# Will this change to a Trainium2 kernel pass its check?

The kernel runs 3 model parts in a row (stable3, qwenmoe, mobilellm) on the 8 cores of one Trainium2 chip. It is written with Tile and Bass and kept as a source tree under src/, which a build step joins into one file. The check builds it, runs it in the instruction-level simulator with the race detector on, and compares the outputs with a reference. The source before the change passes.

## The change

~~~diff
--- a/src/common/arena.py
+++ b/src/common/arena.py
@@ -16,7 +16,7 @@
     "r4": ([128, 48], F32), "gate4": ([128, 144], F32), "up4": ([128, 144], F32), "silu4": ([128, 144], F32), "hid4": ([128, 3, 48], BF16),
     "part4": ([48, 1152], BF16), "got4": ([48, 8, 144], BF16), "y2": ([48, 144], BF16), "out2": ([48, 1152], BF16),
     "got1": ([96, 2048], BF16), "ht2": ([128, 8, 192], BF16), "gotf": ([48, 8, 144], BF16), "gq": ([48, 1922], BF16),
-    "out0": ([96, 2560], BF16), "out1": ([96, 1152], BF16), "out1b": ([96, 896], BF16),
+    "out0": ([96, 2048], BF16), "out0r": ([96, 512], BF16), "out1": ([96, 1152], BF16), "out1b": ([96, 896], BF16),
 }
 ZONES = {
     "low": {
--- a/src/common/exchange.py
+++ b/src/common/exchange.py
@@ -3,8 +3,8 @@
 from concourse.replica_groups import get_cc_xor_peer_info
 from src.common.kit import CORES, F32
 LANDINGS = {
-    "y0 parts": ("got1",), "h2": ("ht2", "ss2_all"), "y1 parts": ("gotf",), "qkv parts": ("gq",), "row parts": ("got2", "got_o"), "mix": ("mt_all",),
-    "h4": ("h4a", "h4b", "ss_all"), "rest parts": ("got2",), "rows": ("out0", "out1"), "mlp parts": ("got4",), "rest rows": ("out1b",),
+    "y0 parts": ("got1",), "h2": ("ht2", "ss2_all"), "y1 parts": ("gotf",), "qkv parts": ("gq",), "row parts": ("got2",), "mix": ("mt_all",),
+    "h4": ("h4a", "h4b", "ss_all"), "rest parts": ("got2", "got_o"), "rows": ("out0", "out1"), "mlp parts": ("got4",), "rest rows": ("out1b", "out0r"),
     "y2 rows": ("out2",),
 }
 class Exchange:
--- a/src/mobilellm/mlp.py
+++ b/src/mobilellm/mlp.py
@@ -51,7 +51,7 @@
 def run(kit):
     mem = kit.mem
     with section(kit, "mo_mlp") as sec:
-        warm(kit, SPARE, 8)
+        warm(kit, SPARE, 3)
         spread = sums(kit, scale(kit))
         hid = hidden(kit, spread)
         warm(kit, SPARE, 1)
--- a/src/qwenmoe/layer.py
+++ b/src/qwenmoe/layer.py
@@ -21,7 +21,7 @@
             hid.append(shown)
         done = down.matmuls(kit, "a", DOWN_A, A, hid[1:])
         shown = down.store(kit, DOWN_A, A, done, mem["part2"])
-        warm(kit, 7, 2)
+        warm(kit, 7, 12)
         ends(sec, shown, *(mem[t] for t in ("ht2", "silu2", "tmp2", "hid2", "gates", "part2", "place", "y0", "gain2", "tab16",
                                           "tab32", "gs2", "ss2_all", "var2", "r2_own", "r2_cols", "minus_half")), *mem.bank)
 def rest(kit, some):
--- a/src/schedule.py
+++ b/src/schedule.py
@@ -17,8 +17,8 @@
 def loads(ins):
     b = qwenmoe_config.loads_down(ins, "b", qwenmoe_config.B)
     return (stable3_config.loads(ins) + qwenmoe_config.loads_in(ins) + qwenmoe_config.loads_down(ins, "a", qwenmoe_config.A)
-            + stable3_rest.loads(ins) + mobilellm_config.loads_project(ins) + mobilellm_config.loads_past(ins, "k") + b[:1]
-            + mobilellm_config.loads_past(ins, "v") + b[1:3] + mobilellm_config.loads_out(ins) + b[3:] + mobilellm_config.loads_mlp(ins))
+            + mobilellm_config.loads_project(ins) + mobilellm_config.loads_past(ins, "k") + b[:1] + mobilellm_config.loads_past(ins, "v")
+            + b[1:3] + mobilellm_config.loads_out(ins) + b[3:] + stable3_rest.loads(ins) + mobilellm_config.loads_mlp(ins))
 def run(tc, ins, outs):
     kit = Kit(tc, ins, outs)
     mem = kit.mem = Arena(kit.nc)
@@ -38,7 +38,6 @@
     x.at("h2").slots_to_all(mem["ht2"], mem["h2t"], mem["ss2_all"], mem["ss2_row"])
     qwenmoe.run(kit, "qw_down_b0")
     x.at("y1 parts").features_to_owners(mem["gotf"], mem["part2"], MINE)
-    stable3_rest.run(kit)
 def third_layer(kit, mem, x):
     nc, outs = kit.nc, kit.outs
     project.run(kit, "mo_up")
@@ -46,25 +45,26 @@
     keys.run(kit)
     qwenmoe.rest(kit, (0,))
     attend.run(kit)
-    x.at("row parts").rows_to_owners((mem["got2"], mem["part2"], 0, 1152), (mem["got_o"], mem["part_o"], 0, 512))
+    x.at("row parts").rows_to_owners((mem["got2"], mem["part2"], 0, 1152))
     x.at("mix").slots_to_all(mem["mt_all"], mem["mt"])
     qwenmoe.rest(kit, (1, 2))
     outputs.rows(kit, "y1a", "got2", 0, 3, 384, 1)
-    outputs.rows(kit, "y0r", "got_o", 0, 1, 512, 7)
     out.run(kit, "mo_down")
     x.at("h4").mine_to_all(mem["h4a"], mem["h4b"], mem["pay"], mem["ss_row"], mem["ss_all"])
     qwenmoe.rest(kit, (3,))
+    stable3_rest.run(kit)
     mlp.run(kit)
-    x.at("rest parts").rows_to_owners((mem["got2"], mem["part2"], 1152, 2048))
-    x.at("rows").to_rank0(row_pieces(mem["out0"], mem["y0"], 4, 512) + row_pieces(mem["out0"], mem["y0r"], 1, 512, 2048)
-                          + row_pieces(mem["out1"], mem["y1a"], 3, 384))
+    x.at("rest parts").rows_to_owners((mem["got2"], mem["part2"], 1152, 2048), (mem["got_o"], mem["part_o"], 0, 512))
+    x.at("rows").to_rank0(row_pieces(mem["out0"], mem["y0"], 4, 512) + row_pieces(mem["out1"], mem["y1a"], 3, 384))
     x.at("mlp parts").features_to_owners(mem["got4"], mem["part4"], MINE)
-    nc.sync.dma_start(out=outs[0][:, :], in_=mem["out0"][:])
+    nc.sync.dma_start(out=outs[0][:, 0:2048], in_=mem["out0"][:])
     nc.sync.dma_start(out=outs[1][:, 0:1152], in_=mem["out1"][:])
     outputs.rows(kit, "y1b", "got2", 1152, 2, 448, 6)
-    x.at("rest rows").to_rank0(row_pieces(mem["out1b"], mem["y1b"], 2, 448))
+    outputs.rows(kit, "y0r", "got_o", 0, 1, 512, 5)
+    x.at("rest rows").to_rank0(row_pieces(mem["out1b"], mem["y1b"], 2, 448) + row_pieces(mem["out0r"], mem["y0r"], 1, 512))
     finish.run(kit)
     x.at("y2 rows").to_rank0(mine_pieces(mem["out2"], mem["y2"], MINE))
     nc.sync.dma_start(out=outs[1][:, 1152:], in_=mem["out1b"][:])
+    nc.sync.dma_start(out=outs[0][:, 2048:], in_=mem["out0r"][:])
     nc.sync.dma_start(out=outs[2][:, :], in_=mem["out2"][:])
 
--- a/src/stable3/layer.py
+++ b/src/stable3/layer.py
@@ -16,7 +16,7 @@
         vectors.load(kit)
         std = norm.stats(kit)
         vectors.made(kit)
-        for name in ("out0", "out1", "out1b", "out2"):
+        for name in ("out0", "out0r", "out1", "out1b", "out2"):
             sec.ends(pool, pool.inc(nc.gpsimd.memset(mem[name][:], 0.0)), mem[name])
         vec = norm.gains(kit)
         ready = norm.features(kit, std, vec)
--- a/src/stable3/rest.py
+++ b/src/stable3/rest.py
@@ -2,7 +2,6 @@
 from src.common.lines import section
 from src.common.products import along
 from src.common.stream import Load
-from src.common.warm import warm
 from src.stable3.config import HID, MAIN
 BANK = 3
 def loads(ins):
@@ -19,6 +18,5 @@
             mms = along(kit, [ps], mem["hid1"][:HID[i], i, :], [w[:HID[i], i, :]], False, i == 6)
         stream.free(mms[-1], "st_rest")
         shown = deal(kit, [(freed, stream.count_of("st_rest"), mem["part_o"][:], ps)])
-        warm(kit, 0, 7)
-        ends(sec, shown, mem["x_all"], mem["hid1"], mem["tab16"], mem["gain2"], mem["part_o"], mem.bank[0], mem.bank[BANK])
+        ends(sec, shown, mem["x_all"], mem["hid1"], mem["tab16"], mem["part_o"], mem.bank[BANK])
 
~~~

## Review

The diff moves stable3_rest.run to just before mlp.run, moves its weight load later, and adds a tile out0r. The first question is where the tiles x_all, hid1, part_o, got_o, y0r and out0r are named in src/.

~~~text
$ grep -rnE '"(x_all|hid1|part_o|got_o|y0r|out0|out0r|out1b)"' src
src/stable3/down.py:7:        along(kit, [mem.bank[b][:96, :]], kit.c16["eighth"][:96, 0:96], [mem["x_all"][:, 512 * n:512 * n + 512]], True, False)
src/stable3/down.py:14:            mms = along(kit, [mem.bank[b][:96, :] for b in DOWN], mem["hid1"][:HID[i], i, :],
src/stable3/norm.py:26:    x, st = kit.mem["x_all"], kit.mem["stat"]
src/stable3/norm.py:38:    x, z, st, ht, vec = mem["x_all"], mem["z1"], mem["stat"], mem["ht1"], mem["vec1f"]
src/stable3/layer.py:8:        kit.x_ready = lines["xin"].inc(nc.sync.dma_start(out=mem["x_all"][:], in_=kit.ins["stable3_x"][:, :]), 16)
src/stable3/layer.py:19:        for name in ("out0", "out1", "out1b", "out2"):
src/stable3/layer.py:30:            for name in ("x_all", "stat", "z1", "ht1", "silu1", "hid1", "part1", "tab16", "tab32", "vec_in", "vec1f", "minus_half"):
src/stable3/rest.py:17:        along(kit, [ps], kit.c16["eighth"][:96, 0:96], [mem["x_all"][:, MAIN:]], True, False)
src/stable3/rest.py:19:            mms = along(kit, [ps], mem["hid1"][:HID[i], i, :], [w[:HID[i], i, :]], False, i == 6)
src/stable3/rest.py:21:        shown = deal(kit, [(freed, stream.count_of("st_rest"), mem["part_o"][:], ps)])
src/stable3/rest.py:23:        ends(sec, shown, mem["x_all"], mem["hid1"], mem["tab16"], mem["gain2"], mem["part_o"], mem.bank[0], mem.bank[BANK])
src/stable3/gate_up.py:33:    s, hid, out = mem["silu1"], mem["hid1"], []
src/schedule.py:49:    x.at("row parts").rows_to_owners((mem["got2"], mem["part2"], 0, 1152), (mem["got_o"], mem["part_o"], 0, 512))
src/schedule.py:53:    outputs.rows(kit, "y0r", "got_o", 0, 1, 512, 7)
src/schedule.py:59:    x.at("rows").to_rank0(row_pieces(mem["out0"], mem["y0"], 4, 512) + row_pieces(mem["out0"], mem["y0r"], 1, 512, 2048)
src/schedule.py:62:    nc.sync.dma_start(out=outs[0][:, :], in_=mem["out0"][:])
src/schedule.py:65:    x.at("rest rows").to_rank0(row_pieces(mem["out1b"], mem["y1b"], 2, 448))
src/schedule.py:68:    nc.sync.dma_start(out=outs[1][:, 1152:], in_=mem["out1b"][:])
src/common/arena.py:6:    "stat": ([128, 64], F32), "x_all": ([96, 2560], BF16), "vec_in": ([10, 512], BF16), "rows": ([4, 864], BF16), "gates_in": ([96, 3], BF16), "vec1f": ([128, 2, 20], F32),
src/common/arena.py:7:    "hid1": ([128, 7, 96], BF16), "y0": ([128, 512], BF16), "gain2": ([128, 512], BF16), "gates": ([128, 4, 96], F32), "ss2_row": ([1, 12], F32),
src/common/arena.py:9:    "hid2": ([128, 12, 96], BF16), "part2": ([96, 2048], BF16), "part_o": ([96, 512], BF16),
src/common/arena.py:10:    "got2": ([96, 2048], BF16), "got_o": ([96, 512], BF16), "y1a": ([96, 384], BF16), "y1b": ([64, 448], BF16), "y0r": ([32, 512], BF16),
src/common/arena.py:19:    "out0": ([96, 2560], BF16), "out1": ([96, 1152], BF16), "out1b": ([96, 896], BF16),
src/common/exchange.py:6:    "y0 parts": ("got1",), "h2": ("ht2", "ss2_all"), "y1 parts": ("gotf",), "qkv parts": ("gq",), "row parts": ("got2", "got_o"), "mix": ("mt_all",),
src/common/exchange.py:7:    "h4": ("h4a", "h4b", "ss_all"), "rest parts": ("got2",), "rows": ("out0", "out1"), "mlp parts": ("got4",), "rest rows": ("out1b",),
~~~

Shapes are in src/common/arena.py lines 6 to 19: x_all, hid1, part_o and the outs are named there, but offsets were not shown. Where in arena.py are x_all, hid1, part_o, got_o and out0r placed, and which tiles share their bytes?

~~~text
$ cat -n src/common/arena.py | sed -n '1,80p'
1	from contextlib import ExitStack
2	from src.common.consts import WIDTH
3	from src.common.kit import BF16, F32
4	FIXED = {
5	    "tab32": ([128, WIDTH], F32), "tab16": ([128, WIDTH], BF16), "place": ([128, 4, 96], BF16), "minus_half": ([128, 12], F32),
6	    "stat": ([128, 64], F32), "x_all": ([96, 2560], BF16), "vec_in": ([10, 512], BF16), "rows": ([4, 864], BF16), "gates_in": ([96, 3], BF16), "vec1f": ([128, 2, 20], F32),
7	    "hid1": ([128, 7, 96], BF16), "y0": ([128, 512], BF16), "gain2": ([128, 512], BF16), "gates": ([128, 4, 96], F32), "ss2_row": ([1, 12], F32),
8	    "ss2_all": ([8, 12], F32), "var2": ([8, 12], F32), "r2_own": ([8, 12], F32),
9	    "hid2": ([128, 12, 96], BF16), "part2": ([96, 2048], BF16), "part_o": ([96, 512], BF16),
10	    "got2": ([96, 2048], BF16), "got_o": ([96, 512], BF16), "y1a": ([96, 384], BF16), "y1b": ([64, 448], BF16), "y0r": ([32, 512], BF16),
11	    "xt": ([128, 2, 48], BF16), "xg": ([128, 2, 48], BF16), "sq3": ([128, 2, 48], F32), "ga": ([128, 2], F32), "turn": ([128, 128], BF16),
12	    "gm": ([128, 2], F32), "qk": ([128, 384], BF16), "v_new": ([32, 384], BF16), "qt": ([128, 3, 4, 6], BF16),
13	    "p": ([108, 193], F32), "pb": ([108, 193], BF16), "pt": ([96, 2, 108], BF16), "dg": ([108, 108], BF16), "pn": ([6, 108], BF16),
14	    "mt": ([128, 9, 6], BF16), "mt_all": ([128, 8, 54], BF16), "x2": ([128, 2, 48], F32), "sq4": ([128, 2, 48], F32), "pay": ([128, 2, 48], BF16),
15	    "ss_row": ([1, 48], F32), "ss_all": ([8, 48], F32), "h4a": ([128, 8, 48], BF16), "h4b": ([128, 48], BF16), "rdiag": ([48, 48], F32),
16	    "r4": ([128, 48], F32), "gate4": ([128, 144], F32), "up4": ([128, 144], F32), "silu4": ([128, 144], F32), "hid4": ([128, 3, 48], BF16),
17	    "part4": ([48, 1152], BF16), "got4": ([48, 8, 144], BF16), "y2": ([48, 144], BF16), "out2": ([48, 1152], BF16),
18	    "got1": ([96, 2048], BF16), "ht2": ([128, 8, 192], BF16), "gotf": ([48, 8, 144], BF16), "gq": ([48, 1922], BF16),
19	    "out0": ([96, 2560], BF16), "out1": ([96, 1152], BF16), "out1b": ([96, 896], BF16),
20	}
21	ZONES = {
22	    "low": {
23	        "z1": (0, [96, 2560], BF16), "ht1": (5120, [128, 20, 96], BF16), "silu1": (8960, [128, 672], F32), "part1": (11648, [96, 2048], BF16),
24	        "kt": (0, [128, 18, 194], BF16), "sparse": (7008, [128, 18 * 134], BF16), "pq": (11840, [48, 1922], BF16), 
25	    },
26	    "high": {
27	        "h2": (0, [128, 512], BF16), "h2t": (1024, [128, 16, 12], BF16), "turn_parts": (1408, [128, 2, 128], F32), "sq2": (2432, [128, 512], F32),
28	        "place32": (4480, [128, 4, 96], F32),
29	        "silu2": (0, [128, 2, 288], F32), "tmp2": (2304, [128, 288], F32),
30	        "gs2": (3456, [128, 288], F32), "r2_cols": (4608, [8, 96], F32),
31	    },
32	}
33	RING = 111 * 1024
34	def size_of(shape, dtype):
35	    n = 4 if dtype == F32 else 2
36	    for d in shape[1:]:
37	        n *= d
38	    return -(-n // 32) * 32
39	class Arena:
40	    def __init__(self, nc):
41	        self.nc, self.stack, self.t = nc, ExitStack(), {}
42	        self.start = -(-nc.sbuf_base // 32) * 32
43	        at = 0
44	        for name, (shape, dtype) in FIXED.items():
45	            self.put(name, shape, dtype, at)
46	            at += size_of(shape, dtype)
47	        for uses in ZONES.values():
48	            for name, (offset, shape, dtype) in uses.items():
49	                self.put(name, shape, dtype, at + offset)
50	            at += max(offset + size_of(shape, dtype) for offset, shape, dtype in uses.values())
51	        self.ring_at = at
52	        self.total = at + RING
53	        self.fence = self.stack.enter_context(nc.sbuf_tensor("arena", [128, self.total // 2], BF16))
54	        self.bank = [self.stack.enter_context(nc.psum_tensor(f"bank{i}", [128, 512], F32)) for i in range(8)]
55	    def put(self, name, shape, dtype, at):
56	        self.t[name] = self.nc.alloc_sbuf_tensor_at(name, shape, dtype, offset=self.start + at)
57	        return self.t[name]
58	    def __getitem__(self, name):
59	        return self.t[name]
~~~

In arena.py lines 4 to 46, each FIXED name has its own bytes; out0 and out0r together use 4096 + 1024 = 5120, the old size of out0. The open memory hazard is the weight ring of RING bytes, line 33, since the load of st_rest moves. The import of Load in src/stable3/rest.py leads to src/common/stream.py; how does it order a load, a free and a reuse?

~~~text
$ cat -n src/common/stream.py | sed -n '1,75p'
1	from dataclasses import dataclass, field
2	from src.common.arena import RING, size_of
3	from src.common.kit import BF16
4	from src.common.lines import Line
5	SEMS = 16
6	@dataclass
7	class Load:
8	    name: str
9	    shape: list
10	    pieces: object
11	    tensor: object = None
12	    ready: int = 0
13	    line: object = None
14	    after: int = -1
15	    dmas: list = field(default_factory=list)
16	class Stream:
17	    def __init__(self, kit, loads):
18	        self.kit, self.loads, self.issued, self.released = kit, loads, 0, 0
19	        self.by_name = {ld.name: ld for ld in loads}
20	        self.lines = [Line(kit.tc, f"load{i}") for i in range(SEMS)]
21	        for line in self.lines:
22	            kit.lines[line.name] = line
23	        self.freed = kit.lines["freed"] = Line(kit.tc, "freed")
24	        self.plan()
25	    def plan(self):
26	        at, spans, counts = 0, [], [0] * SEMS
27	        for i, ld in enumerate(self.loads):
28	            n = size_of(ld.shape, BF16)
29	            if at + n > RING:
30	                at = 0
31	            ld.tensor = self.kit.mem.put(f"w{i}", ld.shape, BF16, self.kit.mem.ring_at + at)
32	            ld.after = max([i - SEMS] + [k for k, (a, b) in enumerate(spans) if a < at + n and at < b])
33	            spans.append((at, at + n))
34	            at += n
35	            ld.line, ld.dmas = self.lines[i % SEMS], ld.pieces(ld.tensor)
36	            counts[i % SEMS] += 16 * len(ld.dmas)
37	            ld.ready = counts[i % SEMS]
38	        for i in range(1, len(self.loads)):
39	            self.loads[i].after = max(self.loads[i].after, self.loads[i - 1].after)
40	    def issue(self, upto, hold=None):
41	        sync = self.kit.nc.sync
42	        if hold:
43	            hold[0].wait(sync, hold[1])
44	        last = self.loads.index(self.by_name[upto])
45	        while self.issued <= last:
46	            ld = self.loads[self.issued]
47	            if ld.after >= 0:
48	                self.freed.wait(sync, ld.after + 1)
49	            for dst, src in ld.dmas:
50	                count = ld.line.inc(sync.dma_start(out=dst, in_=src), 16)
51	            assert count == ld.ready
52	            self.issued += 1
53	    def wait(self, engine, name):
54	        ld = self.by_name[name]
55	        ld.line.wait(engine, ld.ready)
56	        return ld.tensor
57	    def free(self, inst, name):
58	        assert self.loads[self.released].name == name, (name, self.loads[self.released].name)
59	        self.released += 1
60	        self.freed.inc(inst)
61	    def count_of(self, name):
62	        return self.loads.index(self.by_name[name]) + 1
63	    def begin(self):
64	        self.first = self.released, self.issued
65	    def ends(self, sec):
66	        for i in range(self.first[0], self.released):
67	            sec.ends(self.freed, i + 1, self.loads[i].tensor)
68	        for ld in self.loads[max(self.released, self.first[1]):self.issued]:
69	            sec.ends(ld.line, ld.ready, ld.tensor)
~~~

Stream.plan, stream.py lines 25 to 39, recomputes offsets, after and ready from the list order, and free asserts that order at line 58. Issue, lines 40 to 52, blocks the sync engine on freed. Hazards so far: an issue of mlp loads that waits for a later free, got2 and got_o landing counts, and bank 3 reuse. From the diff, what order of runs and issue calls does src/schedule.py have?

~~~text
$ cat -n src/schedule.py | sed -n '1,71p'
1	from concourse.engine_type import EngineType
2	from src.common import consts, outputs, vectors
3	from src.common.arena import Arena
4	from src.common.exchange import Exchange, mine_pieces, row_pieces
5	from src.common.kit import Kit
6	from src.common.lines import Line
7	from src.common.stream import Stream
8	from src.mobilellm import attend, finish, keys, mlp, out, project
9	from src.mobilellm import config as mobilellm_config
10	from src.mobilellm.config import MINE
11	from src.qwenmoe import config as qwenmoe_config
12	from src.qwenmoe import head
13	from src.qwenmoe import layer as qwenmoe
14	from src.stable3 import config as stable3_config
15	from src.stable3 import layer as stable3
16	from src.stable3 import rest as stable3_rest
17	def loads(ins):
18	    b = qwenmoe_config.loads_down(ins, "b", qwenmoe_config.B)
19	    return (stable3_config.loads(ins) + qwenmoe_config.loads_in(ins) + qwenmoe_config.loads_down(ins, "a", qwenmoe_config.A)
20	            + stable3_rest.loads(ins) + mobilellm_config.loads_project(ins) + mobilellm_config.loads_past(ins, "k") + b[:1]
21	            + mobilellm_config.loads_past(ins, "v") + b[1:3] + mobilellm_config.loads_out(ins) + b[3:] + mobilellm_config.loads_mlp(ins))
22	def run(tc, ins, outs):
23	    kit = Kit(tc, ins, outs)
24	    mem = kit.mem = Arena(kit.nc)
25	    kit.lines = {name: Line(tc, name) for name in ("xin", "tab", "vin", "small", "place", "pe", "act", "dve", "pool")}
26	    with mem.stack, tc.manual_schedule(engines={EngineType.Pool, EngineType.SP}), Exchange(kit) as x:
27	        kit.stream = Stream(kit, loads(ins))
28	        consts.embed(kit)
29	        first_layer(kit, mem, x)
30	        second_layer(kit, mem, x)
31	        third_layer(kit, mem, x)
32	def first_layer(kit, mem, x):
33	    stable3.run(kit, "qw_up31")
34	    x.at("y0 parts").rows_to_owners((mem["got1"], mem["part1"], 0, 2048))
35	def second_layer(kit, mem, x):
36	    vectors.spread(kit)
37	    head.run(kit)
38	    x.at("h2").slots_to_all(mem["ht2"], mem["h2t"], mem["ss2_all"], mem["ss2_row"])
39	    qwenmoe.run(kit, "qw_down_b0")
40	    x.at("y1 parts").features_to_owners(mem["gotf"], mem["part2"], MINE)
41	    stable3_rest.run(kit)
42	def third_layer(kit, mem, x):
43	    nc, outs = kit.nc, kit.outs
44	    project.run(kit, "mo_up")
45	    x.at("qkv parts").sequences_to_owners(mem["gq"], mem["pq"])
46	    keys.run(kit)
47	    qwenmoe.rest(kit, (0,))
48	    attend.run(kit)
49	    x.at("row parts").rows_to_owners((mem["got2"], mem["part2"], 0, 1152), (mem["got_o"], mem["part_o"], 0, 512))
50	    x.at("mix").slots_to_all(mem["mt_all"], mem["mt"])
51	    qwenmoe.rest(kit, (1, 2))
52	    outputs.rows(kit, "y1a", "got2", 0, 3, 384, 1)
53	    outputs.rows(kit, "y0r", "got_o", 0, 1, 512, 7)
54	    out.run(kit, "mo_down")
55	    x.at("h4").mine_to_all(mem["h4a"], mem["h4b"], mem["pay"], mem["ss_row"], mem["ss_all"])
56	    qwenmoe.rest(kit, (3,))
57	    mlp.run(kit)
58	    x.at("rest parts").rows_to_owners((mem["got2"], mem["part2"], 1152, 2048))
59	    x.at("rows").to_rank0(row_pieces(mem["out0"], mem["y0"], 4, 512) + row_pieces(mem["out0"], mem["y0r"], 1, 512, 2048)
60	                          + row_pieces(mem["out1"], mem["y1a"], 3, 384))
61	    x.at("mlp parts").features_to_owners(mem["got4"], mem["part4"], MINE)
62	    nc.sync.dma_start(out=outs[0][:, :], in_=mem["out0"][:])
63	    nc.sync.dma_start(out=outs[1][:, 0:1152], in_=mem["out1"][:])
64	    outputs.rows(kit, "y1b", "got2", 1152, 2, 448, 6)
65	    x.at("rest rows").to_rank0(row_pieces(mem["out1b"], mem["y1b"], 2, 448))
66	    finish.run(kit)
67	    x.at("y2 rows").to_rank0(mine_pieces(mem["out2"], mem["y2"], MINE))
68	    nc.sync.dma_start(out=outs[1][:, 1152:], in_=mem["out1b"][:])
69	    nc.sync.dma_start(out=outs[2][:, :], in_=mem["out2"][:])
~~~

Lines 41 and 44 to 58 of schedule.py show the runs: project.run takes mo_up, out.run takes mo_down, and the diff moves the part_o block to rest parts, the second stage that lands in got2. Open: the counts and buffers in an exchange, and part_o's new place. The diff's LANDINGS lies in src/common/exchange.py; which counts and engines send, wait and guard reuse of a landing?

~~~text
$ cat -n src/common/exchange.py | sed -n '1,80p'
1	import concourse.bass as bass
2	from concourse.engine_type import EngineType
3	from concourse.replica_groups import get_cc_xor_peer_info
4	from src.common.kit import CORES, F32
5	LANDINGS = {
6	    "y0 parts": ("got1",), "h2": ("ht2", "ss2_all"), "y1 parts": ("gotf",), "qkv parts": ("gq",), "row parts": ("got2", "got_o"), "mix": ("mt_all",),
7	    "h4": ("h4a", "h4b", "ss_all"), "rest parts": ("got2",), "rows": ("out0", "out1"), "mlp parts": ("got4",), "rest rows": ("out1b",),
8	    "y2 rows": ("out2",),
9	}
10	class Exchange:
11	    def __init__(self, kit):
12	        self.kit, self.mem = kit, kit.mem
13	        names = dict.fromkeys(t for ts in LANDINGS.values() for t in ts)
14	        self.opened = kit.tc.collective(replica_groups=[list(range(CORES))], shared_outs=[kit.mem[t][:] for t in names], sems=len(LANDINGS))
15	    def __enter__(self):
16	        self.cc = self.opened.__enter__()
17	        self.sem = dict(zip(LANDINGS, self.cc.sems))
18	        return self
19	    def __exit__(self, *what):
20	        return self.opened.__exit__(*what)
21	    def at(self, name):
22	        self.came, self.tensors = self.sem[name], [self.mem[t] for t in LANDINGS[name]]
23	        return self
24	    def broadcast(self, dst, src, **pattern):
25	        return self.cc.remote_dma_broadcast_einops(dst, src, remote_sem=self.came, **pattern)
26	    def expect(self, count):
27	        self.cc.wait_inc(self.came, count, acquire=[t[:] for t in self.tensors])
28	    def rows_to_owners(self, *blocks):
29	        n = 0
30	        for dst, src, a, b in blocks:
31	            for half in range(2):
32	                rows = slice(48 * half, 48 * half + 48)
33	                n += self.broadcast(dst[rows, a:b], src[rows, a:b], rearrange="R (S t) n -> S (R t) n", sizes={"t": 6})
34	        self.expect(n)
35	    def features_to_owners(self, dst, src, width):
36	        self.expect(self.broadcast(dst[:], src[0:48, 0:CORES * width], rearrange="R q (S n) -> S q R n", sizes={"n": width}))
37	    def sequences_to_owners(self, dst, src):
38	        self.expect(self.broadcast(dst[:].bitcast(F32), src[:].bitcast(F32), rearrange="R (S t) n -> S (R t) n", sizes={"t": 6}))
39	    def slots_to_all(self, dst, src, rows=None, row=None):
40	        flat = src[:] if len(src.shape) == 2 else src[:].rearrange("p k t -> p (k t)")
41	        n = self.broadcast(dst[:], flat, repeat="R p f -> S p R f")
42	        if row is not None:
43	            n += self.broadcast(rows[:], row[:], repeat="R o f -> S (R o) f")
44	        self.expect(n)
45	    def mine_to_all(self, slots, stack, pay, row, rows):
46	        n = self.broadcast(slots[:], pay[:, 0, :], repeat="R p f -> S p R f")
47	        n += self.broadcast(stack[:], pay[:16, 1, :], repeat="R q f -> S (R q) f")
48	        n += self.broadcast(rows[:], row[:], repeat="R o f -> S (R o) f")
49	        self.expect(n)
50	    def to_rank0(self, pieces):
51	        for arm in self.kit.tc.SwitchCoreId([EngineType.Pool], n=128):
52	            rank = arm.logical % CORES
53	            peer = get_cc_xor_peer_info(arm.logical, rank, node_id_4=arm.node_id_4)
54	            to = {"rid": peer.peer_routing_id, "pnc": peer.peer_pid, "write_sem": self.came.sem}
55	            moves = [([bass.Src(src)], [bass.Dst(place(rank), **to)]) for place, src in pieces]
56	            engines = [e for e in range(16) if peer.peer_dma_mask >> e & 1]
57	            hands = [moves[i::len(engines)] for i in range(min(len(engines), len(moves)))]
58	            self.cc.remote_dma_fused([bass.RemoteDMATransfer(pieces=hand, dma_engine_mask=1 << e) for e, hand in zip(engines, hands)])
59	            if rank == 0:
60	                come = [get_cc_xor_peer_info(arm.logical + r, r, node_id_4=arm.node_id_4).peer_dma_mask for r in range(CORES)]
61	                self.expect(sum(min(bin(m).count("1"), len(moves)) for m in come))
62	def row_pieces(out, src, blocks, width, first=0):
63	    def place(half, n):
64	        return lambda r: out[48 * half + 6 * r:48 * half + 6 * r + 6, first + width * n:first + width * n + width]
65	    return [(place(half, n), src[32 * n + 6 * half:32 * n + 6 * half + 6, 0:width]) for n in range(blocks) for half in range(2)]
66	def mine_pieces(out, src, width):
67	    def place(n):
68	        return lambda r: out[6 * n:6 * n + 6, width * r:width * r + width]
69	    return [(place(n), src[6 * n:6 * n + 6, :]) for n in range(CORES)]
~~~

Exchange gives each stage its own semaphore, exchange.py line 17, adds both blocks' counts at lines 29 to 34, and acquires the LANDINGS tensors, so got_o in rest parts and out0r in rest rows follow the changed table. Open: what the moved section itself issues, waits for and frees. From the diff hunk, what does src/stable3/rest.py wait for and which tiles does it end?

~~~text
$ cat -n src/stable3/rest.py | sed -n '1,40p'
1	from src.common.evacuate import deal, ends
2	from src.common.lines import section
3	from src.common.products import along
4	from src.common.stream import Load
5	from src.common.warm import warm
6	from src.stable3.config import HID, MAIN
7	BANK = 3
8	def loads(ins):
9	    wd = ins["stable3_w_down"]
10	    src = wd[0:768, MAIN:].rearrange("(k p) n -> p k n", p=128)
11	    return [Load("st_rest", [128, 7, 512], lambda t: [(t[:, 0:6, :], src), (t[:96, 6, :], wd[768:864, MAIN:])])]
12	def run(kit):
13	    nc, mem, freed, stream = kit.nc, kit.mem, kit.lines["freed"], kit.stream
14	    with section(kit, "st_rest") as sec:
15	        w = stream.wait(nc.tensor, "st_rest")
16	        ps = mem.bank[BANK][:96, :]
17	        along(kit, [ps], kit.c16["eighth"][:96, 0:96], [mem["x_all"][:, MAIN:]], True, False)
18	        for i in range(7):
19	            mms = along(kit, [ps], mem["hid1"][:HID[i], i, :], [w[:HID[i], i, :]], False, i == 6)
20	        stream.free(mms[-1], "st_rest")
21	        shown = deal(kit, [(freed, stream.count_of("st_rest"), mem["part_o"][:], ps)])
22	        warm(kit, 0, 7)
23	        ends(sec, shown, mem["x_all"], mem["hid1"], mem["tab16"], mem["gain2"], mem["part_o"], mem.bank[0], mem.bank[BANK])
~~~

rest.py lines 15 to 23 wait for st_rest, fill mem.bank[3], free the load and wait on freed at count_of before part_o is written; no issue stands there. Open: what a section guards, and the count that freed reaches. The import in line 2 leads to src/common/lines.py; how do inc, wait and section order outside accesses?

~~~text
$ cat -n src/common/lines.py | sed -n '1,70p'
1	from contextlib import contextmanager
2	class Line:
3	    def __init__(self, tc, name):
4	        self.sem = tc.alloc_semaphore(name)
5	        self.name = name
6	        self.total = 0
7	        self.entry = 0
8	    def inc(self, inst, n=1):
9	        inst.then_inc(self.sem, n)
10	        self.total += n
11	        return self.total
12	    def wait(self, engine, count):
13	        engine.wait_ge(self.sem, max(0, count - self.entry))
14	class Section:
15	    def __init__(self):
16	        self.done = {}
17	    def ends(self, line, count, *tensors):
18	        self.done.setdefault((line.sem, count - line.entry), []).extend(t[:] for t in tensors)
19	@contextmanager
20	def section(kit, name):
21	    for line in kit.lines.values():
22	        line.entry = line.total
23	    kit.stream.begin()
24	    sec = Section()
25	    with kit.tc.tile_critical(name=name, done=sec.done):
26	        yield sec
27	        kit.stream.ends(sec)
28	        for line in kit.lines.values():
29	            if line.total > line.entry:
30	                sec.done.setdefault((line.sem, line.total - line.entry), [])
~~~

lines.py lines 12 to 30: a wait is counted from the section's entry, and line 27 with stream.py 68 hands Tile the loads issued in the section and still held at its end. So an issue in one section that waits for a free of a later section would block the sync engine. From Load and issue in stream.py: which shapes do the loads have, and where are issue and free called?

~~~text
$ grep -rnE 'Load\(|\.issue\(|\.free\(|^(HID|MAIN|A|B|MINE|DOWN_A|DOWN_B|FF|UP|CUT|PARTS|SPLIT|[A-Z_0-9]+(, [A-Z_0-9]+)*) = |def loads' src
src/qwenmoe/down.py:36:        stream.free(mm, load)
src/qwenmoe/experts.py:4:PARTS = ((128, 0, 192), (96, 192, 288))
src/qwenmoe/experts.py:19:            stream.free(mm, load)
src/qwenmoe/config.py:2:D, F = 2048, 352
src/qwenmoe/config.py:3:EXPERTS = 4
src/qwenmoe/config.py:4:J = 2
src/qwenmoe/config.py:5:TILES = 16
src/qwenmoe/config.py:6:CHUNKS = TILES // J
src/qwenmoe/config.py:7:HID = [128, 128, 96]
src/qwenmoe/config.py:8:FOLD, SUM, FLIP = (0, 1), 2, (3, 4)
src/qwenmoe/config.py:9:SCALE = 7
src/qwenmoe/config.py:10:GATE, UP = (0, 2), (1, 3)
src/qwenmoe/config.py:11:HALVES = 2
src/qwenmoe/config.py:12:STEP = CHUNKS // HALVES
src/qwenmoe/config.py:13:A = [(0, 384), (384, 384), (768, 384)]
src/qwenmoe/config.py:14:B = [(1152, 448), (1600, 448)]
src/qwenmoe/config.py:15:DOWN_A, DOWN_B = (4, 5, 6), (5, 6)
src/qwenmoe/config.py:18:def loads_in(ins):
src/qwenmoe/config.py:25:                out.append(Load(f"qw_{name}{e}{h}", [128, STEP, J * F], lambda t, src=src: [(t[:], src)]))
src/qwenmoe/config.py:27:def loads_down(ins, part, cols):
src/qwenmoe/config.py:36:        out.append(Load(f"qw_down_{part}{e}", [128, 3, end - first], pieces))
src/qwenmoe/layer.py:11:        kit.stream.issue(upto)
src/stable3/down.py:16:        stream.free(mms[-1], f"st_down{d}")
src/stable3/config.py:2:D, F = 2560, 864
src/stable3/config.py:3:CHUNKS, J = 5, 4
src/stable3/config.py:4:TILES = CHUNKS * J
src/stable3/config.py:5:HID = [128] * 6 + [96]
src/stable3/config.py:6:GATE, UP = (0, 1), (2, 3)
src/stable3/config.py:7:FLIP = (4, 5, 6, 7)
src/stable3/config.py:8:VEC = 0
src/stable3/config.py:9:DOWN = (4, 5, 6, 7)
src/stable3/config.py:10:MAIN = 2048
src/stable3/config.py:11:DOWN_LOADS = [(0, 1), (2, 3), (4,), (5,), (6,)]
src/stable3/config.py:12:def loads(ins):
src/stable3/config.py:17:            out.append(Load(f"st_{name}{c}", [128, J * F], lambda t, w=w: [(t[:], w)]))
src/stable3/config.py:22:        out.append(Load(f"st_down{d}", [rows, len(tiles), MAIN], lambda t, src=src: [(t[:], src)]))
src/stable3/layer.py:15:        kit.stream.issue("st_down4")
src/stable3/layer.py:28:        kit.stream.issue(upto)
src/stable3/rest.py:7:BANK = 3
src/stable3/rest.py:8:def loads(ins):
(105 lines in all)
~~~

The printed lines give free calls in src/qwenmoe/down.py line 36 and src/stable3/down.py line 16 and issues in two layer.py files; they did not reach the src/mobilellm part, so the shapes of its loads are still open. schedule.py line 9 imports src/mobilellm/config.py; which loads, in which order and size, follow st_rest and precede mo_down?

~~~text
$ cat -n src/mobilellm/config.py | sed -n '1,75p'
1	from src.common.stream import Load
2	D, MINE = 1152, 144
3	SEQ, GROUPS, HEADS, E = 6, 6, 3, 64
4	PAIRS = SEQ * GROUPS // 2
5	PITCH = 134
6	KEYS = 193
7	NEW = 96
8	TILES = 9
9	HID = 3
10	ROWS_MINE = [(0, 128), (128, 16)]
11	PROJECT = (0, 1, 2, 3, 4)
12	XT, SQ = 7, 7
13	SPARE = 4
14	KEY_FLIP = (0, 1)
15	QK, V, SS, FLIP, ROT, SCORES, MIX, PN = (0, 3), 1, 2, 4, 7, 0, 2, 1
16	def loads_project(ins):
17	    def pieces(t):
18	        out = []
19	        for i, (first, rows) in enumerate(ROWS_MINE):
20	            at = 0
21	            for name, width in (("q", D), ("k", 384), ("v", 384)):
22	                out.append((t[:rows, i, at:at + width], ins[f"mobilellm_w_{name}"][first:first + rows, :]))
23	                at += width
24	        return out
25	    return [Load("mo_qkv", [128, 2, 1920], pieces)]
26	def loads_past(ins, name):
27	    src = ins[f"mobilellm_{name}_past"].rearrange("b g (p h) e -> p (b g) (h e)", h=2)
28	    return [Load(f"mo_{name}", [96, 36, 128], lambda t: [(t[:], src)])]
29	def loads_out(ins):
30	    src = ins["mobilellm_w_o"].rearrange("(k p) n -> p k n", p=128)
31	    return [Load("mo_o", [128, TILES, MINE], lambda t: [(t[:], src)])]
32	def loads_mlp(ins):
33	    out = []
34	    for name in ("gate", "up"):
35	        w = ins[f"mobilellm_w_{name}"].rearrange("(r f) n -> r f n", f=MINE)
36	        main, rest = w[:, 0:128].rearrange("r p n -> p r n"), w[:, 128:MINE]
37	        out.append(Load(f"mo_{name}", [128, TILES, 384], lambda t, main=main, rest=rest: [(t[:, 0:8, :], main), (t[:, 8, :], rest)]))
38	    wd = ins["mobilellm_w_down"].rearrange("(k p) n -> p k n", p=128)
39	    return out + [Load("mo_down", [128, HID, D], lambda t: [(t[:], wd)])]
~~~

config.py lines 16 to 39 give the sizes. With the new order mo_qkv wraps to 0, b3 ends at 44832 + 5376 = 50208, so st_rest would take 50208 to 57376 and mo_down 71200 to 78112, likely over qw_in loads alone. Open: issue targets, bank 3 beside mlp, and bank 5. From project.run, out.run and mlp.run in schedule.py: which banks, issues and frees stand in src/mobilellm?

~~~text
$ grep -rnE 'issue\(|upto|free\(|warm\(|bank\[|bank,|section\(|ends\(|BANK' src/mobilellm
src/mobilellm/queries.py:13:        mm = fold(kit, mem.bank[b], sel, [gq[:, 384 * c + 192 * half:384 * c + 192 * half + 192] for c in range(4)], 192)
src/mobilellm/queries.py:14:        jobs.append((pe, pe.inc(mm), qk[:, 192 * half:192 * half + 192], mem.bank[b][:, 0:192]))
src/mobilellm/queries.py:16:    nc.tensor.matmul(mem.bank[SS][:32, 0:1], lhsT=kit.c32["fold6"][:48, 0:32], rhs=squares, start=True, stop=True)
src/mobilellm/queries.py:17:    summed = pe.inc(nc.tensor.matmul(mem.bank[SS][:108, 1:2], lhsT=kit.c32["rows18"][:48, :], rhs=squares, start=True, stop=True))
src/mobilellm/queries.py:18:    v_folded = pe.inc(nc.tensor.matmul(mem.bank[V][0:32, 0:384], lhsT=sel, rhs=gq[:, 1536:1920], start=True, stop=True))
src/mobilellm/queries.py:23:    inv_root(kit, st[:108, 47:48], mem.bank[SS][:108, 1:2], st[:108, 45:46], 1152)
src/mobilellm/queries.py:24:    return inv_root(kit, st[:32, 46:47], mem.bank[SS][:32, 0:1], st[:32, 44:45], 1152)
src/mobilellm/queries.py:32:    warm(kit, ROT, 1)
src/mobilellm/queries.py:35:    turned = pe.inc(nc.tensor.matmul(mem.bank[ROT][:, 0:72], lhsT=mem["turn"][:], rhs=mem["qt"][:].rearrange("p j c b -> p (j c b)"),
src/mobilellm/queries.py:37:    warm(kit, SCORES, 2)
src/mobilellm/queries.py:38:    rot = mem.bank[ROT][:, 0:72].rearrange("p (j c b) -> p j c b", j=3, c=4)
src/mobilellm/queries.py:53:    kit.lines["act"].inc(nc.scalar.activation(out=mem["v_new"][:], in_=mem.bank[V][0:32, 0:384], func=ACT.Copy, scale=st[0:32, 46:47]))
src/mobilellm/mlp.py:13:    total = pe.inc(nc.tensor.matmul(mem.bank[SUM][:48, 0:1], lhsT=mem["ss_all"][:], rhs=kit.c32["ones"][:8, 0:1], start=True, stop=True))
src/mobilellm/mlp.py:15:    rooted = inv_root(kit, st[:48, 51:52], mem.bank[SUM][:48, 0:1], st[:48, 50:51], D)
src/mobilellm/mlp.py:25:                mm = across(kit, [Spot(mem.bank[b], 128, 48 * m, 48)], [w[:, k, 128 * m:128 * m + 128]], h, k == 0, k == TILES - 1)
src/mobilellm/mlp.py:26:        stream.free(mm, f"mo_{name}")
src/mobilellm/mlp.py:29:            spread = kit.lines["pe"].inc(nc.tensor.matmul(mem.bank[SCALE][:, 0:48], lhsT=kit.c32["ones"][:48, :], rhs=mem["rdiag"][:],
src/mobilellm/mlp.py:34:    [(_, at)] = deal(kit, [(kit.lines["pe"], spread, mem["r4"][:], mem.bank[SCALE][:, 0:48])])
src/mobilellm/mlp.py:36:    scaled = [times(kit, mem[f"{name}4"][:].rearrange("p (m t) -> p m t", m=HID), mem.bank[b][:, 0:144].rearrange("p (m t) -> p m t", m=HID), r3,
src/mobilellm/mlp.py:47:            mms = along(kit, [mem.bank[b][:48, 0:384]], mem["hid4"][:, m, :], [w[:, m, 384 * c:384 * c + 384]], m == 0, m == HID - 1)
src/mobilellm/mlp.py:49:    stream.free(mms[-1], "mo_down")
src/mobilellm/mlp.py:53:    with section(kit, "mo_mlp") as sec:
src/mobilellm/mlp.py:54:        warm(kit, SPARE, 8)
src/mobilellm/mlp.py:57:        warm(kit, SPARE, 1)
src/mobilellm/mlp.py:59:        shown = deal(kit, [(*at, mem["part4"][:, 384 * c:384 * c + 384], mem.bank[DOWN[c]][:48, 0:384]) for c, at in enumerate(done)])
src/mobilellm/mlp.py:61:        ends(sec, shown, *(mem[t] for t in names), *(mem.bank[b] for b in (GATE, UP, SUM, SCALE, *DOWN)))
src/mobilellm/project.py:12:            mm = nc.tensor.matmul(mem.bank[XT][:rows, 64 * i:64 * i + 48], lhsT=mem["gotf"][:, r, first:first + rows],
src/mobilellm/project.py:17:        op = nc.vector.tensor_copy(out=xt[:rows, i, :], in_=mem.bank[XT][:rows, 64 * i:64 * i + 48])
src/mobilellm/project.py:34:                mms = along(kit, [mem.bank[SQ][:48, 0:1]], mem["sq3"][:rows, i, :], [kit.c32["ones"][:rows, 0:1]], i == 0, i == 1)
src/mobilellm/project.py:40:            mms = along(kit, [mem.bank[b][:48, 0:384]], mem["xg"][:rows, i, :], [rhs], i == 0, i == 1)
src/mobilellm/project.py:42:    stream.free(mms[-1], "mo_qkv")
src/mobilellm/project.py:44:def run(kit, upto):
src/mobilellm/project.py:47:    with section(kit, "mo_project") as sec:
src/mobilellm/project.py:49:        stream.issue(upto, hold=(kit.lines["pe"], folded))
src/mobilellm/project.py:50:        warm(kit, SPARE, 3)
src/mobilellm/project.py:52:        jobs = [(*at, pq[:, 384 * c:384 * c + 384], mem.bank[b][:48, 0:384]) for c, (at, b) in enumerate(zip(done, PROJECT))]
src/mobilellm/project.py:54:        shown += deal(kit, [(*sums, pq[:, 1920:1922].bitcast(F32), mem.bank[SQ][:48, 0:1])])
src/mobilellm/project.py:56:        ends(sec, shown, *(mem[t] for t in ("gotf", "xt", "xg", "sq3", "pq", "ga", "gain2", "tab16", "tab32")),
src/mobilellm/project.py:57:             *(mem.bank[b] for b in (*PROJECT, XT)))
src/mobilellm/finish.py:6:    with section(kit, "mo_finish") as sec:
(68 lines in all)
~~~

mlp.py lines 26 and 49 free gate, up and down; project.py lines 42 and 49 free mo_qkv and issue with a hold on pe; out.run's lines fell outside the 40 shown. Open: bank 5 for y0r, whose old call used bank 7, and the part that got_o plays. schedule.py imports src/common/outputs.py; which banks and sections does rows use?

~~~text
$ cat -n src/common/outputs.py | sed -n '1,50p'
1	from src.common.evacuate import deal, ends
2	from src.common.lines import section
3	from src.common.products import fold
4	def rows(kit, name, got, first, blocks, width, bank):
5	    mem, pe = kit.mem, kit.lines["pe"]
6	    with section(kit, f"rows_{name}") as sec:
7	        ps = mem.bank[bank]
8	        mm = fold(kit, ps, kit.c16["fold12"][:96, :], [mem[got][:, first + width * n:first + width * n + width] for n in range(blocks)], width)
9	        shown = deal(kit, [(pe, pe.inc(mm), mem[name][:], ps[:32 * blocks, 0:width])])
10	        ends(sec, shown, mem[name], mem[got], mem["tab16"], ps)
~~~

outputs.py lines 6 to 10 put rows in its own section with one bank, so y0r in bank 5 ends through a section of its own. Open: the pool count that the extra out0r memset raises, the readers and writers of gain2, now dropped from rest.py line 23, and what warm does. Which lines in src/ use pool and gain2, issue loads or define warm?

~~~text
$ grep -rnE 'pool\b|gain2"\]|issue\(|def warm|^(GATE|UP|SUM|SCALE|.*DOWN).* = \(?[0-9(]' src
src/qwenmoe/config.py:9:SCALE = 7
src/qwenmoe/config.py:10:GATE, UP = (0, 2), (1, 3)
src/qwenmoe/config.py:15:DOWN_A, DOWN_B = (4, 5, 6), (5, 6)
src/qwenmoe/layer.py:10:            sec.ends(lines["pool"], lines["pool"].inc(nc.gpsimd.memset(mem[name][:], 0.0)), mem[name])
src/qwenmoe/layer.py:11:        kit.stream.issue(upto)
src/qwenmoe/head.py:21:        gained = dve.inc(nc.vector.tensor_tensor(out=h[:], in0=y0[:], in1=mem["gain2"][:], op=ALU.mult))
src/qwenmoe/scale.py:6:    mem, pool = kit.mem, kit.lines["pool"]
src/qwenmoe/scale.py:10:    return times(kit, *spread, own, (pool, rooted))
src/stable3/norm.py:40:    kit.lines["pool"].wait(nc.vector, std)
src/stable3/config.py:6:GATE, UP = (0, 1), (2, 3)
src/stable3/config.py:9:DOWN = (4, 5, 6, 7)
src/stable3/layer.py:13:        pool = lines["pool"]
src/stable3/layer.py:14:        pool.wait(nc.gpsimd, pool.inc(nc.gpsimd.memset(mem["minus_half"][:], -0.5)))
src/stable3/layer.py:15:        kit.stream.issue("st_down4")
src/stable3/layer.py:20:            sec.ends(pool, pool.inc(nc.gpsimd.memset(mem[name][:], 0.0)), mem[name])
src/stable3/layer.py:28:        kit.stream.issue(upto)
src/stable3/layer.py:37:            sec.ends(pool, pool.total, mem[name])
src/stable3/rest.py:23:        ends(sec, shown, mem["x_all"], mem["hid1"], mem["tab16"], mem["gain2"], mem["part_o"], mem.bank[0], mem.bank[BANK])
src/mobilellm/queries.py:48:    nc, mem, st, pool = kit.nc, kit.mem, kit.mem["stat"], kit.lines["pool"]
src/mobilellm/queries.py:49:    pool.wait(nc.vector, rooted)
src/mobilellm/queries.py:51:    pool.wait(nc.scalar, rooted)
src/mobilellm/mlp.py:9:GATE, UP, SUM, SCALE, DOWN = 0, 1, 2, 3, (4, 7, 2)
src/mobilellm/mlp.py:12:    pe, dve, pool = (kit.lines[n] for n in ("pe", "dve", "pool"))
src/mobilellm/mlp.py:16:    pool.wait(nc.vector, rooted)
src/mobilellm/project.py:49:        stream.issue(upto, hold=(kit.lines["pe"], folded))
src/mobilellm/finish.py:3:SUM = 0
src/mobilellm/out.py:17:                    stream.issue(upto, hold=(pe, pe.inc(mm)))
src/schedule.py:25:    kit.lines = {name: Line(tc, name) for name in ("xin", "tab", "vin", "small", "place", "pe", "act", "dve", "pool")}
src/common/warm.py:1:def warm(kit, bank, count):
src/common/warm.py:3:        kit.nc.tensor.matmul(kit.mem.bank[bank][:], lhsT=kit.c16["ident"], rhs=kit.mem["gain2"][:], start=True, stop=True)
src/common/stream.py:40:    def issue(self, upto, hold=None):
src/common/rms.py:3:    nc, dve, pool = kit.nc, kit.lines["dve"], kit.lines["pool"]
src/common/rms.py:7:    return pool.inc(nc.gpsimd.tensor_tensor(out=out, in0=scratch, in1=kit.mem["minus_half"][:rows, 0:cols], op=ALU.pow))
src/common/vectors.py:19:    nc, mem, pool = kit.nc, kit.mem, kit.lines["pool"]
src/common/vectors.py:21:        pool.inc(nc.gpsimd.memset(ap, 1.0))
src/common/vectors.py:22:    pool.wait(nc.gpsimd, pool.inc(nc.gpsimd.memset(mem["place32"][:], 0.0)))
src/common/vectors.py:29:    pe, act, dve, pool = (lines[n] for n in ("pe", "act", "dve", "pool"))
src/common/vectors.py:45:        act.inc(nc.scalar.copy(out=mem["gain2"][:], in_=bank[SPREAD][:]))
~~~

warm.py line 3 reads gain2, so dropping gain2 and bank 0 from the ends of rest.py matches its dropped warm. The pool count stays open in part: stable3/layer.py line 20 takes the returned total, and the pool waits shown take a named count (norm.py 40) or the total that inc returns (stable3/layer.py 14). mlp.py line 9 gives banks 0, 1, 2, 3, 4, 7. Does the changed kernel pass the check?

## Verdict

1. The change moves st_rest behind b3, sends part_o with rest parts, splits out0 and alters warm counts.
2. Ring: 106496 + 7680 = 114176 exceeds 113664, so mo_qkv wraps to 0. st_rest takes 50208 to 57376, over qw_in loads 25 to 27; gate, up and down end at 64288, 71200 and 78112. Their after values reach 27, 28, 29 and 30, by overlap and i - 16 (stream.py 32). These are qw_in loads, likely freed in qwenmoe.run before project.run issues (project.py 49), so sync should not block.
3. Free order: schedule runs b3, rest, mlp, as the new list; the assert at stream.py 58 holds. count_of in rest.py 21 follows the list.
4. Load to use: st_rest is issued with mo_up and handed to Tile by lines.py 27 and stream.py 68.
5. Bank 3: rest and mlp SCALE share it; rest.py 23 ends it. Bank 5 of y0r is ended by outputs.py 10.
6. Exchange: got_o and out0r are in the changed LANDINGS; exchange.py 29 to 34 and 61 recompute counts. out0 plus out0r keep 5120 bytes.
7. warm reads gain2 (warm.py 3), so the dropped ends fit.
8. The ring weighs most and comes out clean. Open, weighed as small: the inside of tile_critical and the qwenmoe section's tail with twelve warms.

Forecast: passes.

## The check

~~~text
tile_stack_stable3_qwenmoe_mobilellm.py: 38 modules, 1341 lines
Relative error of output 0 in the simulator: 3.066e-03
Relative error of output 1 in the simulator: 4.715e-03
Relative error of output 2 in the simulator: 6.189e-03
1 passed
~~~

## What the pass rests on

The check passed, with relative errors from 3.066e-03 to 6.189e-03. The moved section rests on its wait on freed at count_of in src/stable3/rest.py, a number that follows the load list. rest.py imports deal from src/common/evacuate.py; which engine waits on which line there before it reads the bank?

~~~text
$ grep -rnE . src/common/evacuate.py
1:def deal(kit, jobs, order="dve act"):
2:    nc = kit.nc
3:    engines = {"dve": (nc.vector, nc.vector.tensor_copy), "act": (nc.scalar, nc.scalar.copy)}
4:    names, out = order.split(), []
5:    for i, (line, count, dst, src) in enumerate(jobs):
6:        name = names[i % len(names)]
7:        eng, copy = engines[name]
8:        line.wait(eng, count)
9:        out.append((kit.lines[name], kit.lines[name].inc(copy(out=dst, in_=src))))
10:    return out
11:def ends(sec, shown, *tensors):
12:    last = {}
13:    for line, count in shown:
14:        last[line] = max(count, last.get(line, 0))
15:    for line, count in last.items():
16:        for t in tensors:
17:            sec.ends(line, count, t)
~~~

Which lines in src/ name count_of, and how often does each occur?

~~~text
$ grep -rnE count_of src
src/qwenmoe/down.py:35:                done += [(pe, pe.inc(mm))] if i < len(cols) - 1 else [(kit.lines["freed"], stream.count_of(load))]
src/qwenmoe/experts.py:33:    scaled_g = times_rows(gs, g, 3, [(dve, scaled), (dve, tmp_read), (freed, stream.count_of(f"qw_gate{e}1"))])
src/qwenmoe/experts.py:37:    waits = [(act, silued), (freed, stream.count_of(f"qw_up{e}1"))]
src/stable3/down.py:17:    return [(pe, pe.inc(mm)) for mm in mms[:3]] + [(kit.lines["freed"], stream.count_of("st_down4"))]
src/stable3/rest.py:20:        shown = deal(kit, [(freed, stream.count_of("st_rest"), mem["part_o"][:], ps)])
src/stable3/gate_up.py:37:        ready = silu(kit, part, mem.bank[GATE[bank]][:rows, cols], freed, stream.count_of("st_gate4"))
src/stable3/gate_up.py:38:        up = (kit.lines["pe"], up_done) if bank == 0 else (freed, stream.count_of("st_up4"))
src/mobilellm/mlp.py:37:                    (dve, at), (freed, stream.count_of(f"mo_{name}"))) for name, b in (("gate", GATE), ("up", UP))]
src/mobilellm/mlp.py:48:        done.append((pe, pe.inc(mms[-1])) if c < 2 else (kit.lines["freed"], stream.count_of("mo_down")))
src/mobilellm/project.py:41:        done.append((pe, pe.inc(mms[-1])) if c < 4 else (kit.lines["freed"], stream.count_of("mo_qkv")))
src/mobilellm/attend.py:26:    done, out = (kit.lines["freed"], stream.count_of("mo_v")), []
src/mobilellm/out.py:19:        freed.wait(nc.vector, stream.count_of("mo_o"))
src/mobilellm/keys.py:23:                done = (kit.lines["freed"], stream.count_of("mo_k"))
src/common/stream.py:61:    def count_of(self, name):
~~~

evacuate.py line 8 makes the DVE wait for the given count before line 9 copies the bank, and rest.py line 20 of the changed kernel holds the sole count_of for st_rest. In the old list st_rest stood at index 35, so its count was 36. Does the kernel fail when that old number stays while the section moves?

The wait on freed at stream.count_of("st_rest") keeps the DVE copy from bank 3 to part_o behind the last matmul of the section. The count follows the load list: index 43 now, so 44, with 43 loads freed at entry, and lines.py line 13 waits for 44 - 43 = 1. With the old position's 36 the same line gives max(0, 36 - 43) = 0, so the DVE waits for nothing from the matmuls. It should read bank 3 while the tensor engine accumulates there, and the race detector should likely report it.

~~~diff
--- a/src/stable3/rest.py
+++ b/src/stable3/rest.py
@@ -17,6 +17,6 @@
         for i in range(7):
             mms = along(kit, [ps], mem["hid1"][:HID[i], i, :], [w[:HID[i], i, :]], False, i == 6)
         stream.free(mms[-1], "st_rest")
-        shown = deal(kit, [(freed, stream.count_of("st_rest"), mem["part_o"][:], ps)])
+        shown = deal(kit, [(freed, 36, mem["part_o"][:], ps)])
         ends(sec, shown, mem["x_all"], mem["hid1"], mem["tab16"], mem["part_o"], mem.bank[BANK])
 
~~~

A data race: the run likely stops with RaceCondition on PSUM bank 3, between the DVE tensor_copy in src/common/evacuate.py and the st_rest matmuls of the tensor engine.

~~~text
tile_stack_stable3_qwenmoe_mobilellm.py: 38 modules, 1341 lines
E   concourse.bass_interp.WorkerRaceCondition: Worker process crashed during simulation: 2 (exit code 1), 3 (exit code 1), 4 (exit code 1), 5 (exit code 1), 6 (exit code 1), 7 (exit code 1), 8 (exit code 1)
E   Worker 2 raised bass_rust.PsumBankConflict: PSUM bank conflict (core 1): DVE READ(bank3) and the earlier PE WRITE(bank3) both use PSUM bank 3, partitions 0-31, and nothing orders them: the earlier instruction is PE instruction #1074 and engine DVE is only synchronized with PE instructions through #1071. Two engines may not access one 2048-byte PSUM bank within the same 32-partition quadrant at the same time, reads included and whether or not their bytes overlap (here partitions 0-95 on PE and 0-95 on DVE): the bank is one single-ported RAM per partition and the hardware does not arbitrate. On trn2 the NEFF runs to completion and NRT reports TRAINIUM_NC_ERROR_TYPE_PSUM_COLLISION (NRT_EXEC_COMPLETED_WITH_ERR, code 1004), a colliding read can return corrupted data and a colliding Activation or DVE write is mostly dropped; measured for every pairing of a PE write, an Activation read or write and a DVE read or write in one block, clean across quadrants and across banks. Order the two with a semaphore wait, or put them on different banks. (neuron-cc's scheduler fences such pairs, in a 
E   Prior Instruction I-1980 :  PE Matmult out=[dt.float32@bank3_set:[[512, 96], [1, 512]]] in=[dt.bfloat16@timed_kernel/w43_225_set+512:[[3584, 128], [1, 512]], dt.bfloat16@timed_kernel/hid1_104_set+96:[[672, 128], [1, 96]]] start_tensor_calc=False stop_tensor_calc=False tile_size=(128, 128) tile_position=(0, 0)  layer=timed_kernel
E   Current Instruction I-1987 : DVE TensorCopy wait:S[dve]>=84 out=[dt.bfloat16@timed_kernel/part_o_114_set:[[512, 96], [1, 512]]] in=[dt.float32@bank3_set:[[512, 96], [1, 512]]]  update:S[dve]++1 layer=timed_kernel
E   Prior WRITE AP: PhysicalAccessPattern(ap=[[512, 96], [1, 512]], offset=0, dtype=dt.float32, dynamic_ap_info=None, memref='bank3', memsetref='bank3_set', shape_register=None, bass_ap=None)
E   Current READ AP: PhysicalAccessPattern(ap=[[512, 96], [1, 512]], offset=0, dtype=dt.float32, dynamic_ap_info=None, memref='bank3', memsetref='bank3_set', shape_register=None, bass_ap=None)
E   Prior Instruction Traceback:
E     File "test_sim_stack_stable3_qwenmoe_mobilellm.py", line 1161, in test_tile_stack_stable3_qwenmoe_mobilellm
E       _rtest()
E     File "test_sim_stack_stable3_qwenmoe_mobilellm.py", line 867, in test_tile_stack_stable3_qwenmoe_mobilellm
E       _ret = tile_stack_stable3_qwenmoe_mobilellm_kernel(tc, ins, outs)
E     File "src/main.py:6, in tile_stack_stable3_qwenmoe_mobilellm_kernel
E       schedule__run(tc, ins, outs)
E     File "src/schedule.py:31, in schedule__run
E       schedule__third_layer(kit, mem, x)
E     File "src/schedule.py:55, in schedule__third_layer
E       stable3_rest__run(kit)
E     File "src/stable3/rest.py:18, in stable3_rest__run
E       mms = common_products__along(kit, [ps], mem["hid1"][:stable3_config__HID[i], i, :], [w[:stable3_config__HID[i], i, :]], False, i == 6)
E     File "src/common/products.py:10, in common_products__along
E       return [kit.nc.tensor.matmul(out, lhsT=hidden, rhs=row, start=start, stop=stop, skip_group_check=True) for out, row in zip(outs, rows)]
E   Current Instruction Traceback:
E     File "test_sim_stack_stable3_qwenmoe_mobilellm.py", line 1161, in test_tile_stack_stable3_qwenmoe_mobilellm
E       _rtest()
E     File "test_sim_stack_stable3_qwenmoe_mobilellm.py", line 867, in test_tile_stack_stable3_qwenmoe_mobilellm
E       _ret = tile_stack_stable3_qwenmoe_mobilellm_kernel(tc, ins, outs)
E     File "src/main.py:6, in tile_stack_stable3_qwenmoe_mobilellm_kernel
E       schedule__run(tc, ins, outs)
E     File "src/schedule.py:31, in schedule__run
E       schedule__third_layer(kit, mem, x)
E     File "src/schedule.py:55, in schedule__third_layer
E       stable3_rest__run(kit)
E     File "src/stable3/rest.py:20, in stable3_rest__run
E       shown = common_evacuate__deal(kit, [(freed, 36, mem["part_o"][:], ps)])
E     File "src/common/evacuate.py:9, in common_evacuate__deal
E       out.append((kit.lines[name], kit.lines[name].inc(copy(out=dst, in_=src))))
E   (The other workers' errors are in this exception's `raised`, and on stderr.)
1 failed
~~~

## Why

In src/stable3/rest.py, the DVE copy from PSUM bank 3 to part_o waits on freed at stream.count_of("st_rest"). The change puts the load at index 43 (w43 in the message), so the count is 44; by the free order that src/common/stream.py line 58 asserts, 43 frees precede the section, and src/common/lines.py line 13 waits for 1. With 36, the old count, that wait became 0, and worker 2 raised PsumBankConflict: nothing ordered the DVE read of bank 3 after a PE matmul of st_rest. This bears out that wait alone; no run isolates the ring offsets, the changed LANDINGS, the warm counts or the split of out0.

The bank 3 copy held with a freed count matching st_rest's place in the load list, and failed with a count already passed at section entry.

Read before the verdict: src/common/arena.py:1-80, src/common/stream.py:1-75, src/schedule.py:1-71, src/common/exchange.py:1-80, src/stable3/rest.py:1-40, src/common/lines.py:1-70, src/mobilellm/config.py:1-75, src/common/outputs.py:1-50.
